# Will this change to a Trainium2 kernel pass its check?

The kernel runs 3 model parts in a row (whispe, codegen350, persimmon) on the 8 cores of one Trainium2 chip. It is written with Tile and Bass and kept as a source tree under src/, which a build step joins into one file. The check builds it, runs it in the instruction-level simulator with the race detector on, and compares the outputs with a reference. The source before the change passes.

## The change

~~~diff
--- a/src/common/sems.py
+++ b/src/common/sems.py
@@ -11,7 +11,7 @@
     rq sw t2 r1 rr vt vtt ve
     sq fa fu bc br be bs bu
     f3 y3
-    sent sent_p0 sent_p1 got0 got1 got20 got21 got22 got23 fin
+    sent sent_p0 sent_p1 got0 got0b got1 got20 got21 got22 got23 fin
 """.split()
 REMOTE = """
     hello
--- a/src/main.py
+++ b/src/main.py
@@ -17,7 +17,8 @@
     nc = tc.nc
     with ExitStack() as stack:
         K = Kit(tc, ins, outs, Arena(nc, stack), Sems(tc))
-        K.y0 = nc.dram_tensor("y0_rows", [768, 1024], BF, addr_space="Shared")
+        K.y0 = nc.dram_tensor("y0_rows", [512, 1024], BF, addr_space="Shared")
+        K.y0b = nc.dram_tensor("y0_last", [256, 1024], BF, addr_space="Shared")
         K.y1 = nc.dram_tensor("y1_rows", [512, 1024], BF, addr_space="Shared")
         K.y2 = [nc.dram_tensor(f"y2_cols{n}", [256, 512], BF, addr_space="Shared") for n in range(4)]
         layers(K)
--- a/src/schedule.py
+++ b/src/schedule.py
@@ -74,7 +74,7 @@
         qkv.keep(K, b, x)
 def whispe_rounds(K):
     A = first.HEADS
-    ahead = {(0, 0): (1, 1), (0, 3): (2, 0), (1, 0): (2, 1)}
+    ahead = {(0, 1): (1, 1), (0, 4): (2, 0), (1, 1): (2, 1)}
     for b in range(3):
         for k in range(6):
             attention.piece(K, A, b, b, k)
@@ -83,11 +83,11 @@
             if (b, k) in ahead:
                 r, T = ahead[b, k]
                 attention.score_half(K, A, r, r, T)
-            if (b, k) in ((0, 4), (1, 2)):
+            if (b, k) in ((0, 5), (1, 3)):
                 if b == 0:
                     K.pe.wait_ge(K.sem.colv, 1)
                 attention.maxima_row(K, A, b + 1, b + 1, bank=7)
-            if (b, k) == (1, 4):
+            if (b, k) == (1, 5):
                 tables.turn(K)
             if (b, k) == (2, 2):
                 oproj.turn(K, 0)
@@ -138,9 +138,9 @@
             quadnorm.combine(K, 3)
             norm2.finish(K, 0)
             fuse.chunk(K, 3)
+    quadnorm.turn(K, 3, 0)
     fuse.chunk(K, 4)
     ffn1.down_first(K, 2)
-    quadnorm.turn(K, 3, 0)
     out1.add(K, 1)
     norm2.read(K, 1)
     pieces1(K, 2)
@@ -154,9 +154,9 @@
         ffn1.deal(K, b, n)
 def codegen(K):
     A = second.HEADS
+    quadnorm.turn(K, 4, 1)
     qkv2.project(K, 0)
     qkv2.take(K, 0)
-    quadnorm.turn(K, 4, 1)
     qkv2.rotate(K, 0)
     qkv2.turn_values(K, 0)
     ffn2.up(K, 0, 0)
@@ -171,21 +171,21 @@
     heads2(K, 1)
     out1.send(K, 0)
     out1.send(K, 1)
-    for pair in range(2):
-        ffn2.up(K, 1, pair)
-        ffn2.gelu(K, 1, pair)
-    K.act.preload_act_table_set("exp_and_others")
+    ffn2.up(K, 1, 0)
+    ffn2.gelu(K, 1, 0)
     qkv2.wait_heads(K)
     attention.score_half(K, A, 3, 1, 0)
+    ffn2.up(K, 1, 1)
+    ffn2.gelu(K, 1, 1)
+    K.act.preload_act_table_set("exp_and_others")
+    attention.score_half(K, A, 3, 1, 1)
     ffn2.up(K, 0, 1, tiles=(0,))
-    attention.score_half(K, A, 3, 1, 1)
+    attention.maxima_row(K, A, 3, 1)
     ffn2.up(K, 0, 1, tiles=(1,))
-    attention.maxima_row(K, A, 3, 1)
-    out1.add(K, 2)
     attention.piece(K, A, 3, 1, 0)
     attention.piece(K, A, 3, 1, 1)
     K.pe.wait_ge(K.sem.ge, 18)
-    K.pe.wait_ge(K.sem.yq, 3)
+    K.pe.wait_ge(K.sem.hs, 5)
     attention.score_half(K, A, 4, 0, 0, banks=(0, 6))
     attention.piece(K, A, 3, 1, 2)
     attention.values(K, A, 3, 1, 0)
@@ -196,11 +196,13 @@
     attention.values(K, A, 3, 1, 3)
     ffn2.mixed(K, 1)
     attention.maxima_row(K, A, 4, 0, bank=0)
+    out1.add(K, 2)
     ffn2.down_first(K, 1)
     attention.piece(K, A, 4, 0, 0)
     attention.piece(K, A, 4, 0, 1)
     ffn2.turn_mix(K, 1)
     pieces2(K, 1)
+    K.pool.wait_ge(K.sem.r_p[3][1], exchange.HERE)
     out1.send(K, 2)
     attention.values(K, A, 4, 0, 0)
     attention.values(K, A, 4, 0, 1)
@@ -241,8 +243,7 @@
         if m == 2:
             out2.add(K, 0)
             out2.send(K, 0)
-    K.sp.wait_ge(K.sem.r_h[5], exchange.HERE)
-    landed_rows(K, K.sp, (0, 1, 2), K.sem.got0)
+    landed_rows(K, K.pool, (2,), K.sem.got0b)
     landed_rows(K, K.pool, (3, 4), K.sem.got1)
     for n in range(4):
         for T in range(2):
@@ -273,10 +274,11 @@
     stream.stream(K, first.load("wo0"), loads1.loads(K))
     stream.stream(K, second.load("wq"), loads2.loads(K))
     stream.stream(K, third.load("wu0"), loads3.loads(K))
+    landed_rows(K, K.sp, (0, 1), K.sem.got0)
 def layers(K):
     S, m = K.sem, K.mem
     prelude(K)
-    done = {(S.got0, 1): [K.y0[:, :]], (S.got1, 1): [K.y1[:, :]], **{(S.got2[n], 1): [K.y2[n][:, :]] for n in range(4)}, (S.fin, 2): [*(t[:] for t in m.placed), m.psum[:]]}
+    done = {(S.got0, 1): [K.y0[:, :]], (S.got0b, 1): [K.y0b[:, :]], (S.got1, 1): [K.y1[:, :]], **{(S.got2[n], 1): [K.y2[n][:, :]] for n in range(4)}, (S.fin, 2): [*(t[:] for t in m.placed), m.psum[:]]}
     with K.tc.tile_critical(name="layers", done=done):
         weights(K)
         whispe_heads(K)
@@ -285,7 +287,8 @@
         codegen(K)
         persimmon(K)
         finish(K)
-    K.sp.dma_start(out=K.outs[0][:, :], in_=K.y0[:, :])
+    K.sp.dma_start(out=K.outs[0][0:512, :], in_=K.y0[:, :])
+    K.sp.dma_start(out=K.outs[0][512:768, :], in_=K.y0b[:, :])
     K.sp.dma_start(out=K.outs[1][:, :], in_=K.y1[:, :])
     for n in range(4):
         K.sp.dma_start(out=K.outs[2][:, 512 * n : 512 * n + 512], in_=K.y2[n][:, :])
--- a/src/whispe/out.py
+++ b/src/whispe/out.py
@@ -5,5 +5,5 @@
     K.dve.wait_ge(K.sem.zc, b + 1)
     fold.output_rows(K, b, K.mem.z[:, b, :])
 def send(K, b):
-    fold.send_rows(K, b, K.y0[block(b), :])
+    fold.send_rows(K, b, K.y0[block(b), :] if b < 2 else K.y0b[:, :])
 
~~~

## Review

This read is to show how src/schedule.py orders its first calls: which wait calls stand before and after the score_half and maxima_row calls?

~~~text
$ cat -n src/schedule.py | sed -n '1,80p'
1	from src.codegen350 import config as second
2	from src.codegen350 import ffn as ffn2
3	from src.codegen350 import loads as loads2
4	from src.codegen350 import norm as norm2
5	from src.codegen350 import out as out2
6	from src.codegen350 import qkv as qkv2
7	from src.codegen350 import tables
8	from src.common import attention, consts, exchange, quadnorm, stream, vectors
9	from src.common.exchange import SENT, SHARED
10	from src.persimmon import config as third
11	from src.persimmon import ffn as ffn3
12	from src.persimmon import fuse
13	from src.persimmon import loads as loads3
14	from src.persimmon import norm as norm3
15	from src.persimmon import out as out3
16	from src.whispe import config as first
17	from src.whispe import ffn as ffn1
18	from src.whispe import loads as loads1
19	from src.whispe import norm_in, oproj, qkv
20	from src.whispe import out as out1
21	def prelude(K):
22	    consts.vectors(K)
23	    consts.units(K)
24	    consts.masks(K)
25	    consts.first_columns(K)
26	def whispe_heads(K):
27	    A = first.HEADS
28	    K.act.preload_act_table_set("exp_and_others")
29	    consts.warm(K, 40, 6)
30	    vectors.quad_tables(K)
31	    K.pe.wait_ge(K.sem.tq4, 2)
32	    stats(K, 0)
33	    for i in (0, 1):
34	        norm_in.normalize(K, i)
35	        norm_in.turn(K, i)
36	    consts.warm(K, 12, 6)
37	    stats(K, 1)
38	    norm_in.gain(K, 0)
39	    for i in (2, 3):
40	        norm_in.normalize(K, i)
41	        norm_in.turn(K, i)
42	    stats(K, 2)
43	    qkv.project(K, 0)
44	    norm_in.gain(K, 1)
45	    keep(K, 0)
46	    for i in (4, 5):
47	        norm_in.normalize(K, i)
48	        norm_in.turn(K, i)
49	    qkv.project(K, 1)
50	    norm_in.gain(K, 2)
51	    keep(K, 1)
52	    qkv.project(K, 2)
53	    keep(K, 2)
54	    exchange.hello(K)
55	    tables.widen(K)
56	    K.pe.wait_ge(K.sem.hev, 20)
57	    K.pe.wait_ge(K.sem.hevv, 4)
58	    K.pe.wait_ge(K.sem.qe, 8)
59	    attention.score_half(K, A, 0, 0, 0)
60	    K.pe.wait_ge(K.sem.qe, 9)
61	    consts.warm(K, 8, 4)
62	    attention.score_half(K, A, 0, 0, 1, banks=(4, 6), after=0)
63	    K.pe.wait_ge(K.sem.mx, 2)
64	    consts.warm(K, 14, 0)
65	    attention.maxima_row(K, A, 0, 0)
66	    attention.score_half(K, A, 1, 1, 0)
67	    vectors.later_vectors(K)
68	    K.pe.wait_ge(K.sem.aug, 12)
69	def stats(K, b):
70	    for i in (2 * b, 2 * b + 1):
71	        norm_in.stats(K, i)
72	def keep(K, b):
73	    for x in range(3):
74	        qkv.keep(K, b, x)
75	def whispe_rounds(K):
76	    A = first.HEADS
77	    ahead = {(0, 0): (1, 1), (0, 3): (2, 0), (1, 0): (2, 1)}
78	    for b in range(3):
79	        for k in range(6):
80	            attention.piece(K, A, b, b, k)
~~~

This read is to show the middle of src/schedule.py: in what order do the Whisper rounds and the first feed-forward part issue their calls?

~~~text
$ cat -n src/schedule.py | sed -n '76,155p'
76	    A = first.HEADS
77	    ahead = {(0, 0): (1, 1), (0, 3): (2, 0), (1, 0): (2, 1)}
78	    for b in range(3):
79	        for k in range(6):
80	            attention.piece(K, A, b, b, k)
81	            if k >= 2:
82	                attention.values(K, A, b, b, k - 2)
83	            if (b, k) in ahead:
84	                r, T = ahead[b, k]
85	                attention.score_half(K, A, r, r, T)
86	            if (b, k) in ((0, 4), (1, 2)):
87	                if b == 0:
88	                    K.pe.wait_ge(K.sem.colv, 1)
89	                attention.maxima_row(K, A, b + 1, b + 1, bank=7)
90	            if (b, k) == (1, 4):
91	                tables.turn(K)
92	            if (b, k) == (2, 2):
93	                oproj.turn(K, 0)
94	            if (b, k) == (2, 3):
95	                oproj.project(K, 0)
96	        attention.values(K, A, b, b, 4)
97	        attention.values(K, A, b, b, 5)
98	        if b == 0:
99	            exchange.wait_hello(K)
100	        oproj.deal_mix(K, b)
101	def whispe_ffn(K):
102	    quadnorm.combine(K, 0)
103	    oproj.finish(K, 0)
104	    oproj.turn(K, 1)
105	    quadnorm.turn(K, 0, 0)
106	    oproj.project(K, 1)
107	    quadnorm.combine(K, 1)
108	    oproj.finish(K, 1)
109	    consts.warm(K, 24, 0)
110	    for m in range(4):
111	        ffn1.up(K, 0, m)
112	        if m == 1:
113	            quadnorm.turn(K, 1, 1)
114	            oproj.turn(K, 2)
115	        if m == 2:
116	            oproj.project(K, 2)
117	    ffn1.down_first(K, 0)
118	    quadnorm.combine(K, 2)
119	    oproj.finish(K, 2)
120	    pieces1(K, 0)
121	    deal1(K, 0)
122	    for m in range(4):
123	        ffn1.up(K, 1, m)
124	        if m == 0:
125	            quadnorm.turn(K, 2, 2)
126	        if m % 2:
127	            fuse.chunk(K, m // 2)
128	    ffn1.down_first(K, 1)
129	    fuse.chunk(K, 2)
130	    pieces1(K, 1)
131	    deal1(K, 1)
132	    out1.add(K, 0)
133	    norm2.read(K, 0)
134	    fuse.columns(K)
135	    for m in range(4):
136	        ffn1.up(K, 2, m)
137	        if m == 1:
138	            quadnorm.combine(K, 3)
139	            norm2.finish(K, 0)
140	            fuse.chunk(K, 3)
141	    fuse.chunk(K, 4)
142	    ffn1.down_first(K, 2)
143	    quadnorm.turn(K, 3, 0)
144	    out1.add(K, 1)
145	    norm2.read(K, 1)
146	    pieces1(K, 2)
147	    quadnorm.combine(K, 4)
148	    norm2.finish(K, 1)
149	def pieces1(K, b):
150	    for n, T in ffn1.PIECES:
151	        ffn1.down(K, b, n, T)
152	def deal1(K, b):
153	    for n in range(2):
154	        ffn1.deal(K, b, n)
155	def codegen(K):
~~~

This read is to show the next part of src/schedule.py: where does codegen place its waits?

~~~text
$ cat -n src/schedule.py | sed -n '155,234p'
155	def codegen(K):
156	    A = second.HEADS
157	    qkv2.project(K, 0)
158	    qkv2.take(K, 0)
159	    quadnorm.turn(K, 4, 1)
160	    qkv2.rotate(K, 0)
161	    qkv2.turn_values(K, 0)
162	    ffn2.up(K, 0, 0)
163	    ffn2.gelu(K, 0, 0)
164	    for c in (5, 6, 7):
165	        fuse.chunk(K, c)
166	    K.pool.wait_ge(*quadnorm.arrived(K, 4))
167	    deal1(K, 2)
168	    K.pe.wait_ge(K.sem.rq, 2)
169	    K.pe.wait_ge(K.sem.ve, 1)
170	    consts.warm(K, 16, 2)
171	    heads2(K, 1)
172	    out1.send(K, 0)
173	    out1.send(K, 1)
174	    for pair in range(2):
175	        ffn2.up(K, 1, pair)
176	        ffn2.gelu(K, 1, pair)
177	    K.act.preload_act_table_set("exp_and_others")
178	    qkv2.wait_heads(K)
179	    attention.score_half(K, A, 3, 1, 0)
180	    ffn2.up(K, 0, 1, tiles=(0,))
181	    attention.score_half(K, A, 3, 1, 1)
182	    ffn2.up(K, 0, 1, tiles=(1,))
183	    attention.maxima_row(K, A, 3, 1)
184	    out1.add(K, 2)
185	    attention.piece(K, A, 3, 1, 0)
186	    attention.piece(K, A, 3, 1, 1)
187	    K.pe.wait_ge(K.sem.ge, 18)
188	    K.pe.wait_ge(K.sem.yq, 3)
189	    attention.score_half(K, A, 4, 0, 0, banks=(0, 6))
190	    attention.piece(K, A, 3, 1, 2)
191	    attention.values(K, A, 3, 1, 0)
192	    attention.piece(K, A, 3, 1, 3)
193	    attention.values(K, A, 3, 1, 1)
194	    attention.score_half(K, A, 4, 0, 1, banks=(0, 6))
195	    attention.values(K, A, 3, 1, 2)
196	    attention.values(K, A, 3, 1, 3)
197	    ffn2.mixed(K, 1)
198	    attention.maxima_row(K, A, 4, 0, bank=0)
199	    ffn2.down_first(K, 1)
200	    attention.piece(K, A, 4, 0, 0)
201	    attention.piece(K, A, 4, 0, 1)
202	    ffn2.turn_mix(K, 1)
203	    pieces2(K, 1)
204	    out1.send(K, 2)
205	    attention.values(K, A, 4, 0, 0)
206	    attention.values(K, A, 4, 0, 1)
207	    ffn2.mixed(K, 0)
208	    ffn2.gelu(K, 0, 1)
209	    ffn2.down_first(K, 0)
210	    ffn2.turn_mix(K, 0)
211	    out2.add(K, 1)
212	    norm3.read(K)
213	    for T in range(2):
214	        ffn2.down(K, 0, 0, T)
215	    quadnorm.combine(K, 5)
216	    norm3.finish(K)
217	    ffn2.down(K, 0, 1, 0)
218	    quadnorm.turn(K, 5, 2)
219	    ffn2.down(K, 0, 1, 1)
220	    for n in range(2):
221	        ffn2.deal(K, 0, n)
222	    out2.send(K, 1)
223	def heads2(K, b):
224	    qkv2.project(K, b)
225	    qkv2.take(K, b)
226	    qkv2.rotate(K, b)
227	    qkv2.turn_values(K, b)
228	def pieces2(K, b):
229	    for n in range(2):
230	        for T in range(2):
231	            ffn2.down(K, b, n, T)
232	        ffn2.deal(K, b, n)
233	def persimmon(K):
234	    fuse.bias_rows(K)
~~~

The reads showed that attention.maxima_row is called with bank=7 and bank=0 and score_half with banks=(4, 6) and (0, 6), and that codegen calls out1.add(K, 2) at line 184 before the yq wait at 188, which the change replaces by an hs wait of 5. What waits, banks and tiles does src/common/attention.py give to these functions in its first 80 lines?

~~~text
$ cat -n src/common/attention.py | sed -n '1,80p'
1	from dataclasses import dataclass
2	from src.common.kit import ACT, ALU, AX, BF, block, heads
3	SCALE = 0.125
4	@dataclass(frozen=True)
5	class Attention:
6	    keys: int
7	    causal: bool
8	    piece0: dict
9	    score_banks: tuple
10	    mix_bank: int
11	    def chunks(self, b):
12	        return min(2 * b + 2, self.keys // 128) if self.causal else self.keys // 128
13	    def first(self, b, k):
14	        return max(0, 128 * k - 256 * b) if self.causal else 0
15	def score_half(K, A, r, b, T, banks=None, after=None):
16	    S, m, banks = K.sem, K.mem, banks or A.score_banks
17	    q0 = 256 * b + 128 * T
18	    top = q0 + 128 if A.causal else A.keys
19	    out = [m.bank(banks[h], 2 if A.keys > 512 else 1) for h in range(2)]
20	    K.pe.wait_ge(S.mx, 4 * r + 2 * T if after is None else after)
21	    spans = [(k, min(top, k + 512)) for k in range(0, top, 512)]
22	    for k0, k1 in spans:
23	        for h in range(2):
24	            last = not A.causal and k1 == top
25	            ins = K.pe.matmul(out[h][:, k0:k1], lhsT=m.qn[heads(h), q0 : q0 + 128], rhs=m.kn[heads(h), k0:k1], start=True, stop=not A.causal or k1 < top)
26	            if last:
27	                ins.then_inc(S.sc, 1)
28	    if A.causal:
29	        for h in range(2):
30	            K.pe.matmul(out[h][:, q0:top], lhsT=m.ident[:], rhs=m.mask_qk[:], start=False, stop=True).then_inc(S.sc, 1)
31	    K.dve.wait_ge(S.sc, 4 * r + 2 * T + 2)
32	    width = 1024 if A.keys > 512 else 512
33	    step = (banks[1] - banks[0]) * 512 // width
34	    first = banks[0] * 512 // width
35	    both = m.psum[:].rearrange("q (x k) -> q x k", k=width)[:, first : first + step + 1 : step, 0:top]
36	    K.dve.tensor_reduce(out=m.mcol[:, r % 2, T::2], in_=both, axis=AX.X, op=ALU.max, negate=True).then_inc(S.mx, 2)
37	def maxima_row(K, A, r, b, bank=None):
38	    S, m, n = K.sem, K.mem, A.piece0[r]
39	    out = m.bank(4 + n % 2 if bank is None else bank).bitcast(BF)[64:65, 0:512]
40	    K.pe.wait_ge(S.mx, 4 * r + 4)
41	    if n >= 2 and bank is None:
42	        K.pe.wait_ge(S.ex, n - 1)
43	    for i in range(4):
44	        ins = K.pe.transpose(out[:, 128 * i : 128 * i + 128], m.mcol[:, r % 2, i : i + 1], m.ident[:])
45	    ins.then_inc(S.mr, 1)
46	    K.act.wait_ge(S.mr, r + 1)
47	    K.act.copy(out=m.qa[64:65, :, block(b)], in_=out.rearrange("o (h q) -> o h q", h=2)).then_inc(S.mq, 1)
48	def piece(K, A, r, b, k):
49	    S, m, n, f = K.sem, K.mem, A.piece0[r] + k, A.first(b, k)
50	    bank = m.bank(4 + n % 2)
51	    if k == 0:
52	        K.pe.wait_ge(S.mq, r + 1)
53	    if n >= 2:
54	        K.pe.wait_ge(S.ex, n - 1)
55	    diagonal = A.causal and 128 * k >= 256 * b
56	    K.pe.matmul(bank[:, 0:256], lhsT=m.ident[:], rhs=m.qn[:, 0:256], start=True, stop=True)
57	    for h in range(2):
58	        at = 256 * h + f
59	        ins = K.pe.matmul(bank[:, at : 256 * h + 256], lhsT=m.ka[:, h, 128 * k : 128 * k + 128], rhs=m.qa[:, h, 256 * b + f : 256 * b + 256], start=True, stop=not diagonal)
60	        if diagonal:
61	            ins = K.pe.matmul(bank[:, at : at + 128], lhsT=m.ident[:], rhs=m.mask_kq[:], start=False, stop=True)
62	    ins.then_inc(S.s2, 1)
63	    K.act.wait_ge(S.s2, n + 1)
64	    if n >= 4:
65	        K.act.wait_ge(S.av, n - 3)
66	    both = bank.rearrange("k (h q) -> k h q", h=2)
67	    K.act.activation(out=m.pT[:, n % 4, :, f:256], in_=both[:, :, f:256], func=ACT.Exp, scale=SCALE).then_inc(S.ex, 1)
68	def values(K, A, r, b, k):
69	    S, m, n = K.sem, K.mem, A.piece0[r] + k
70	    bank = m.bank(A.mix_bank)
71	    K.pe.wait_ge(S.ex, n + 1)
72	    if k == 0 and r:
73	        K.pe.wait_ge(S.mix, r)
74	        if r == 4:
75	            K.pe.wait_ge(S.mg, 4)
76	    for T in range(2):
77	        if A.causal and 128 * k >= 256 * b + 128 * (T + 1):
78	            continue
79	        for h in range(2):
80	            ins = K.pe.matmul(
~~~

The schedule shows waits on yq and, in the change, on hs and r_p. Which lines of src/ name the semaphores yq, hs, got0, r_h, r_p and zc, so that writers and waiters are listed?

~~~text
$ grep -rnE '\.(yq|hs|got0|r_h|r_p|zc|mx|rz)\b' src
src/schedule.py:63:    K.pe.wait_ge(K.sem.mx, 2)
src/schedule.py:188:    K.pe.wait_ge(K.sem.yq, 3)
src/schedule.py:244:    K.sp.wait_ge(K.sem.r_h[5], exchange.HERE)
src/schedule.py:245:    landed_rows(K, K.sp, (0, 1, 2), K.sem.got0)
src/schedule.py:279:    done = {(S.got0, 1): [K.y0[:, :]], (S.got1, 1): [K.y1[:, :]], **{(S.got2[n], 1): [K.y2[n][:, :]] for n in range(4)}, (S.fin, 2): [*(t[:] for t in m.placed), m.psum[:]]}
src/common/fold.py:6:        K.pe.wait_ge(S.yq, f)
src/common/fold.py:7:        K.pe.wait_ge(S.hs, f + 3 if f < 3 else f + 2)
src/common/fold.py:11:        K.pe.wait_ge(S.r_p[f][n], HERE)
src/common/fold.py:19:    K.dve.tensor_tensor(out=m.y[:, f, :], in0=m.bank(6)[:, 0:256], in1=residual, op=ALU.add).then_inc(S.yq, 1)
src/common/fold.py:21:    K.pool.wait_ge(K.sem.yq, f + 1)
src/common/quadnorm.py:45:    K.act.copy(out=m.hT[:, q, :], in_=out).then_inc(S.hs, 1)
src/common/quadnorm.py:46:    K.pool.wait_ge(S.hs, q + 1)
src/common/quadnorm.py:47:    gather(K, m.every[:, slot], m.hT[:, q, :], S.r_h[q])
src/common/quadnorm.py:53:    return K.sem.r_h[q], HERE
src/common/attention.py:20:    K.pe.wait_ge(S.mx, 4 * r + 2 * T if after is None else after)
src/common/attention.py:36:    K.dve.tensor_reduce(out=m.mcol[:, r % 2, T::2], in_=both, axis=AX.X, op=ALU.max, negate=True).then_inc(S.mx, 2)
src/common/attention.py:40:    K.pe.wait_ge(S.mx, 4 * r + 4)
src/common/sems.py:34:        self.r_h = [getattr(self, f"r_h{q}") for q in range(6)]
src/common/sems.py:35:        self.r_p = [[getattr(self, f"r_p{f}{n}") for n in range(2)] for f in range(5)]
src/whispe/ffn.py:38:    ffn.deal(K, b, n, mem.pe[:, b, :, half], mem.part[:, b % 2, :, half], S.r_p[b][n], (S.sent_p0, S.sent_p1)[b % 2])
src/whispe/out.py:5:    K.dve.wait_ge(K.sem.zc, b + 1)
src/whispe/oproj.py:20:        K.pe.wait_ge(S.hs, 1)
src/whispe/oproj.py:42:    K.dve.tensor_tensor(out=m.z[:, b, :], in0=out, in1=m.xq[:, b, :], op=ALU.add).then_inc(S.zc, 1)
src/whispe/oproj.py:43:    K.dve.wait_ge(S.zc, b + 1)
src/persimmon/norm.py:4:    K.dve.wait_ge(K.sem.yq, ROWS + 1)
src/persimmon/out.py:10:        K.pe.wait_ge(S.yq, 5)
src/persimmon/out.py:11:        K.pe.wait_ge(S.hs, 6)
src/codegen350/norm.py:3:    K.dve.wait_ge(K.sem.yq, b + 1)
src/codegen350/ffn.py:53:    ffn.deal(K, i, n, mem.pe[:, b, :, half], mem.part[:, b, :, half], S.r_p[i][n], (S.sent_p0, S.sent_p1)[b])
~~~

The change names fold.output_rows and fold.send_rows in src/whispe/out.py. What engine, tile and semaphore does src/common/fold.py use for them?

~~~text
$ cat -n src/common/fold.py | sed -n '1,80p'
1	from src.common.exchange import HERE, place_rows
2	from src.common.kit import ALU, quarter, rows_of
3	def fold(K, f, slot, at):
4	    S, m, out = K.sem, K.mem, K.mem.bank(6)[:, 0:256]
5	    if f:
6	        K.pe.wait_ge(S.yq, f)
7	        K.pe.wait_ge(S.hs, f + 3 if f < 3 else f + 2)
8	    for j in range(4):
9	        K.pe.matmul(out[rows_of(j)], lhsT=m.ones[at : at + 1, 0:32], rhs=m.bd12[at : at + 1, quarter(j)], start=True, stop=False)
10	    for n in range(2):
11	        K.pe.wait_ge(S.r_p[f][n], HERE)
12	        for T in range(2):
13	            for j in (2 * n, 2 * n + 1):
14	                t = K.pe.matmul(out[rows_of(j)], lhsT=m.sel[:, T, :], rhs=m.pe[:, slot, T, quarter(j)], start=False, stop=T == 1)
15	    t.then_inc(S.fo, 1)
16	def output_rows(K, f, residual):
17	    S, m = K.sem, K.mem
18	    K.dve.wait_ge(S.fo, f + 1)
19	    K.dve.tensor_tensor(out=m.y[:, f, :], in0=m.bank(6)[:, 0:256], in1=residual, op=ALU.add).then_inc(S.yq, 1)
20	def send_rows(K, f, dst):
21	    K.pool.wait_ge(K.sem.yq, f + 1)
22	    place_rows(K, dst, K.mem.y[:, f, :], K.sem.r_y[f])
~~~

The schedule shows quadnorm.turn moved ahead of fuse.chunk and of qkv2.project. What banks, waits and increments does src/common/quadnorm.py show?

~~~text
$ cat -n src/common/quadnorm.py | sed -n '1,80p'
1	from src.common.exchange import HERE, gather
2	from src.common.kit import ALU, BF, EPS
3	DV0 = 12
4	def chain_bank(K, q):
5	    return K.mem.bank(7 if q in (0, 2) else 6)
6	def read(K, q, src):
7	    S, st, mv = K.sem, K.mem.stat[:, q, :], K.mem.mv[:, q, :]
8	    K.dve.bn_stats(out=st, in_=src).then_inc(S.dv, 1)
9	    K.dve.wait_ge(S.dv, DV0 + 4 * q + 1)
10	    K.dve.bn_aggr(out=mv, in_=st).then_inc(S.dv, 1)
11	    K.dve.wait_ge(S.dv, DV0 + 4 * q + 2)
12	    K.dve.scalar_tensor_tensor(out=mv[:, 1:2], in0=mv[:, 0:1], scalar=mv[:, 0:1], in1=mv[:, 1:2], op0=ALU.mult, op1=ALU.add).then_inc(S.cmb, 1)
13	def combine(K, q):
14	    S, m = K.sem, K.mem
15	    K.pe.wait_ge(S.cmb, q + 1)
16	    K.pe.matmul(chain_bank(K, q)[:, 256:258], lhsT=m.quad[:].rearrange("k j t -> k (j t)"), rhs=m.mv[:, q, :], start=True, stop=True).then_inc(S.cmo, 1)
17	def finish(K, q, src, gain=None, bias=None):
18	    S, m = K.sem, K.mem
19	    mom = chain_bank(K, q)[:, 256:258]
20	    cent, out, var, rstd = m.cent[:, q % 2, :], m.hq[:, q % 2, :], m.var[:, q : q + 1], m.rstd[:, q : q + 1]
21	    K.dve.wait_ge(S.cmo, q + 1)
22	    K.dve.tensor_scalar(out=var, in0=mom[:, 0:1], scalar1=mom[:, 0:1], scalar2=mom[:, 1:2], op0=ALU.mult, op1=ALU.subtract).then_inc(S.dv, 1)
23	    K.dve.wait_ge(S.dv, DV0 + 4 * q + 3)
24	    K.dve.tensor_scalar(out=var, in0=var, scalar1=-1.0, scalar2=EPS, op0=ALU.mult, op1=ALU.add).then_inc(S.vr, 1)
25	    K.pool.wait_ge(S.vr, q + 1)
26	    K.pool.tensor_tensor(out=rstd, in0=var, in1=m.half[:], op=ALU.pow).then_inc(S.pw, 1)
27	    if gain is not None:
28	        K.dve.scalar_tensor_tensor(out=cent, in0=src, scalar=mom[:, 0:1], in1=gain, op0=ALU.subtract, op1=ALU.mult).then_inc(S.dv, 1)
29	        K.dve.wait_ge(S.dv, DV0 + 4 * q + 4)
30	    K.dve.wait_ge(S.pw, q + 1)
31	    if q >= 2:
32	        K.dve.wait_ge(S.tq, q - 1)
33	    if gain is not None:
34	        K.dve.scalar_tensor_tensor(out=out, in0=cent, scalar=rstd, in1=bias, op0=ALU.mult, op1=ALU.add).then_inc(S.hq, 1)
35	    else:
36	        K.dve.tensor_scalar(out=out, in0=src, scalar1=mom[:, 0:1], scalar2=rstd, op0=ALU.subtract, op1=ALU.mult).then_inc(S.hq, 1)
37	def turn(K, q, slot):
38	    S, m = K.sem, K.mem
39	    out = chain_bank(K, q).bitcast(BF)[:, 640:896]
40	    K.pe.wait_ge(S.hq, q + 1)
41	    for u in range(2):
42	        t = K.pe.transpose(out[:, 128 * u : 128 * u + 128], m.hq[:, q % 2, u:256:2], m.ident[:])
43	    t.then_inc(S.tq, 1)
44	    K.act.wait_ge(S.tq, q + 1)
45	    K.act.copy(out=m.hT[:, q, :], in_=out).then_inc(S.hs, 1)
46	    K.pool.wait_ge(S.hs, q + 1)
47	    gather(K, m.every[:, slot], m.hT[:, q, :], S.r_h[q])
48	def gathered(K, slot, c):
49	    j, u = divmod(c, 2)
50	    at = 32 * (4 * u + j)
51	    return K.mem.every[:, slot, :, at : at + 32]
52	def arrived(K, q):
53	    return K.sem.r_h[q], HERE
~~~

Answered: fold writes bank 6, waits yq and hs, and reads m.pe; turn and combine share bank 6 or 7. Open hazards: bank sharing, pe lifetimes, the r_p wait. The r_p semaphores are passed to the deals at src/whispe/ffn.py line 38 and src/codegen350/ffn.py line 53. Which index i does deal use for b = 1, and which waits do up, gelu and down use there?

~~~text
$ cat -n src/codegen350/ffn.py | sed -n '1,70p'
1	from src.codegen350.config import CHUNKS, HEADS, ROUND, load
2	from src.common import ffn, quadnorm
3	from src.common.attention import mix
4	from src.common.kit import BF, halves_first
5	from src.common.stream import landed
6	NUMBER = {(0, 0): 12, (1, 0): 14, (1, 1): 16, (0, 1): 18}
7	GELUS = {0: (14, 20), 1: (16, 18)}
8	def up(K, b, pair, tiles=(0, 1)):
9	    if (b, pair) == (0, 0):
10	        for j in range(4):
11	            K.pe.wait_ge(*landed(K, load(f"wu{j}")))
12	    for e in tiles:
13	        ffn.up(K, NUMBER[b, pair] + e, 2 * pair + e, K.mem.wu2, CHUNKS, lambda c: quadnorm.gathered(K, b, c))
14	def gelu(K, b, pair):
15	    K.act.wait_ge(K.sem.dn, 12)
16	    for e in range(2):
17	        m = 2 * pair + e
18	        ffn.gelu(K, NUMBER[b, pair] + e, K.mem.colb[:, 2 + e, 2 + pair : 3 + pair], K.mem.hid[:, b, m, :])
19	def turn_mix(K, b):
20	    S, m, r = K.sem, K.mem, ROUND[b]
21	    out = m.bank(HEADS.mix_bank).bitcast(BF)[:, 640:896]
22	    K.pe.wait_ge(S.mix, r + 1)
23	    for T in range(2):
24	        ins = K.pe.transpose(out[:, 128 * T : 128 * T + 128], m.mix[:, r, T, :], m.ident[:])
25	    ins.then_inc(S.mt, 1)
26	    K.act.wait_ge(S.mt, r + 1)
27	    K.act.copy(out=halves_first(m.mixT[:, b, :]), in_=out.rearrange("q (s T p) -> q s T p", s=8, T=2)).then_inc(S.mg, 1)
28	def mixed(K, b):
29	    mix(K, HEADS, ROUND[b], b)
30	def terms(K, b):
31	    return [(K.mem.hid[:, b, k, :], K.mem.wd2[:, k, :]) for k in range(4)], [(K.mem.mixT[:, b, :], K.mem.wo2)]
32	def down_first(K, b):
33	    i, hidden = ROUND[b], terms(K, b)[0]
34	    if i == 3:
35	        for name in ("wo", "wd0", "wd1", "wd2", "wd3"):
36	            K.pe.wait_ge(*landed(K, load(name)))
37	    for pair in range(2):
38	        K.pe.wait_ge(K.sem.ge, GELUS[b][pair])
39	        for T in range(2):
40	            ffn.down(K, i, 0, T, hidden[2 * pair : 2 * pair + 2], start=pair == 0, stop=False)
41	def down(K, b, n, T):
42	    S, mem, i = K.sem, K.mem, ROUND[b]
43	    if (n, T) == (0, 0):
44	        K.pe.wait_ge(S.mg, i + 1)
45	    if (i, n, T) == (3, 1, 0):
46	        K.pe.wait_ge(S.ex, 24)
47	    hidden, mixed_rows = terms(K, b)
48	    ffn.down(K, i, n, T, mixed_rows if n == 0 else hidden + mixed_rows, start=n > 0)
49	    sent = [((S.sent_p0, 64), (S.sent_p1, 32))[b]] if n == 0 else []
50	    ffn.keep(K, i, n, T, mem.part[:, b, T, 512 * n : 512 * n + 512], sent)
51	def deal(K, b, n):
52	    S, mem, i, half = K.sem, K.mem, ROUND[b], slice(512 * n, 512 * n + 512)
53	    ffn.deal(K, i, n, mem.pe[:, b, :, half], mem.part[:, b, :, half], S.r_p[i][n], (S.sent_p0, S.sent_p1)[b])
~~~

Attention takes score_banks and mix_bank from a config object. Which lines of src/ name score_banks, mix_bank, piece0, HEADS or a bank call, so that the sharing of banks 0 to 7 can be listed?

~~~text
$ grep -rnE 'score_banks|mix_bank|piece0|HEADS =|Attention\(|bank\(' src
src/common/arena.py:66:    def bank(self, i, n=1):
src/common/consts.py:54:    out = K.mem.bank(7).bitcast(BF)
src/common/consts.py:61:        K.pe.matmul(K.mem.bank(bank)[:, 0:128], lhsT=K.mem.ident[:], rhs=K.mem.ident[:], start=True, stop=True)
src/common/vectors.py:5:        K.pe.matmul(m.bank(a)[:, 0:256], lhsT=m.spread[rows_of(a)][0:4], rhs=m.vecq[rows_of(a)][0:4], start=True, stop=True).then_inc(S.tp4, 1)
src/common/vectors.py:8:        K.act.copy(out=m.tableq[:, a : a + 2, :], in_=m.bank(a, 2).rearrange("p (a c) -> p a c", a=2)[:, :, 0:256]).then_inc(S.tq4, 1)
src/common/vectors.py:11:    out = m.bank(7).bitcast(BF)
src/common/fold.py:4:    S, m, out = K.sem, K.mem, K.mem.bank(6)[:, 0:256]
src/common/fold.py:19:    K.dve.tensor_tensor(out=m.y[:, f, :], in0=m.bank(6)[:, 0:256], in1=residual, op=ALU.add).then_inc(S.yq, 1)
src/common/quadnorm.py:4:def chain_bank(K, q):
src/common/quadnorm.py:5:    return K.mem.bank(7 if q in (0, 2) else 6)
src/common/quadnorm.py:16:    K.pe.matmul(chain_bank(K, q)[:, 256:258], lhsT=m.quad[:].rearrange("k j t -> k (j t)"), rhs=m.mv[:, q, :], start=True, stop=True).then_inc(S.cmo, 1)
src/common/quadnorm.py:19:    mom = chain_bank(K, q)[:, 256:258]
src/common/quadnorm.py:39:    out = chain_bank(K, q).bitcast(BF)[:, 640:896]
src/common/attention.py:8:    piece0: dict
src/common/attention.py:9:    score_banks: tuple
src/common/attention.py:10:    mix_bank: int
src/common/attention.py:16:    S, m, banks = K.sem, K.mem, banks or A.score_banks
src/common/attention.py:19:    out = [m.bank(banks[h], 2 if A.keys > 512 else 1) for h in range(2)]
src/common/attention.py:38:    S, m, n = K.sem, K.mem, A.piece0[r]
src/common/attention.py:39:    out = m.bank(4 + n % 2 if bank is None else bank).bitcast(BF)[64:65, 0:512]
src/common/attention.py:49:    S, m, n, f = K.sem, K.mem, A.piece0[r] + k, A.first(b, k)
src/common/attention.py:50:    bank = m.bank(4 + n % 2)
src/common/attention.py:69:    S, m, n = K.sem, K.mem, A.piece0[r] + k
src/common/attention.py:70:    bank = m.bank(A.mix_bank)
src/common/attention.py:87:    rows = m.bank(A.mix_bank)[:, 0:260].rearrange("q (g c) -> q g c", g=4)
src/common/attention.py:88:    K.dve.wait_ge(S.av, A.piece0[r] + A.chunks(b))
src/common/ffn.py:4:    return K.mem.bank(t % 4 // 2)[:, 256 * (t % 2) : 256 * (t % 2) + 256]
src/common/ffn.py:22:            K.mem.bank(2 + d % 4), lhsT=l[:, 128 * T : 128 * T + 128], rhs=r[:, 512 * n : 512 * n + 512],
src/common/ffn.py:33:    (K.act.copy if T == 0 else K.dve.tensor_copy)(out=dst, in_=K.mem.bank(2 + d % 4)).then_inc((S.ea, S.ev)[T], 1)
src/whispe/config.py:4:HEADS = Attention(keys=768, causal=False, piece0={0: 0, 1: 6, 2: 12}, score_banks=(0, 2), mix_bank=6)
src/whispe/norm_in.py:23:    return K.mem.bank(2 * (b % 2), 2).bitcast(BF).rearrange("p (c t) -> p c t", c=8)
src/whispe/qkv.py:6:    return K.mem.bank(4 + b % 2)
src/whispe/qkv.py:8:    return K.mem.bank(6 + b % 2)[:, 0:256]
src/whispe/oproj.py:14:    out = quadnorm.chain_bank(K, b).bitcast(BF)[:, 640:896]
src/whispe/oproj.py:28:    S, m, out = K.sem, K.mem, quadnorm.chain_bank(K, b)[:, 0:256]
src/persimmon/fuse.py:33:                    m.bank(n)[32 * g : 32 * g + 32], lhsT=m.bcol[:, c, :], rhs=m.wu3[:, c, 512 * n : 512 * n + 512], start=s == 0, stop=s == 3
src/persimmon/fuse.py:38:        K.act.copy(out=m.brow[:, 512 * n : 512 * n + 512], in_=m.bank(n)).then_inc(S.be, 1)
src/persimmon/fuse.py:40:    S, m, out = K.sem, K.mem, K.mem.bank(7)[:, 0:8]
src/persimmon/out.py:8:    S, m, out = K.sem, K.mem, K.mem.bank(6 + n % 2)[:, 0:128]
src/codegen350/config.py:6:HEADS = Attention(keys=512, causal=True, piece0={3: 18, 4: 22}, score_banks=(2, 3), mix_bank=7)
(48 lines in all)
~~~

Fold 2 reads m.pe, m.sel, m.bd12, m.ones and m.z later than before. Which lines of src/ name pe, z, y, every or part of the memory object?

~~~text
$ grep -rnE '\b(m|mem|K\.mem)\.(pe|z|y|part|every|hT|hq|mv)\b|"(pe|z|y|part|every|hT|hq)"' src
src/common/arena.py:44:    ("mix", [128, 5, 2, 128], BF), ("mixT", [128, 2, 256], BF), ("mixg", [32, 3, 8, 128], BF), ("mixgT", [128, 2, 8, 32], BF), ("xq", [128, 3, 256], BF), ("z", [128, 3, 256], F32),
src/common/arena.py:46:    ("cent", [128, 2, 256], F32), ("hq", [128, 2, 256], BF), ("hT", [128, 6, 256], BF),
src/common/arena.py:47:    ("every", [128, 3, 8, 256], BF), ("hid", [128, 2, 4, 256], BF), ("part", [128, 2, 2, 1024], BF), ("pe", [128, 3, 2, 1024], BF),
src/common/arena.py:48:    ("y", [128, 5, 256], BF), ("y3", [128, 4, 128], BF),
src/common/arena.py:51:E0, _ = lay(E["pe"][2], ("wide", [128, 2, 4, 128], BF))
src/common/fold.py:14:                t = K.pe.matmul(out[rows_of(j)], lhsT=m.sel[:, T, :], rhs=m.pe[:, slot, T, quarter(j)], start=False, stop=T == 1)
src/common/fold.py:19:    K.dve.tensor_tensor(out=m.y[:, f, :], in0=m.bank(6)[:, 0:256], in1=residual, op=ALU.add).then_inc(S.yq, 1)
src/common/fold.py:22:    place_rows(K, dst, K.mem.y[:, f, :], K.sem.r_y[f])
src/common/quadnorm.py:7:    S, st, mv = K.sem, K.mem.stat[:, q, :], K.mem.mv[:, q, :]
src/common/quadnorm.py:16:    K.pe.matmul(chain_bank(K, q)[:, 256:258], lhsT=m.quad[:].rearrange("k j t -> k (j t)"), rhs=m.mv[:, q, :], start=True, stop=True).then_inc(S.cmo, 1)
src/common/quadnorm.py:20:    cent, out, var, rstd = m.cent[:, q % 2, :], m.hq[:, q % 2, :], m.var[:, q : q + 1], m.rstd[:, q : q + 1]
src/common/quadnorm.py:42:        t = K.pe.transpose(out[:, 128 * u : 128 * u + 128], m.hq[:, q % 2, u:256:2], m.ident[:])
src/common/quadnorm.py:45:    K.act.copy(out=m.hT[:, q, :], in_=out).then_inc(S.hs, 1)
src/common/quadnorm.py:47:    gather(K, m.every[:, slot], m.hT[:, q, :], S.r_h[q])
src/common/quadnorm.py:51:    return K.mem.every[:, slot, :, at : at + 32]
src/whispe/ffn.py:35:    ffn.keep(K, b, n, T, mem.part[:, b % 2, T, 512 * n : 512 * n + 512], sent)
src/whispe/ffn.py:38:    ffn.deal(K, b, n, mem.pe[:, b, :, half], mem.part[:, b % 2, :, half], S.r_p[b][n], (S.sent_p0, S.sent_p1)[b % 2])
src/whispe/out.py:6:    fold.output_rows(K, b, K.mem.z[:, b, :])
src/whispe/oproj.py:42:    K.dve.tensor_tensor(out=m.z[:, b, :], in0=out, in1=m.xq[:, b, :], op=ALU.add).then_inc(S.zc, 1)
src/whispe/oproj.py:44:    quadnorm.read(K, b, m.z[:, b, :])
src/whispe/oproj.py:49:    quadnorm.finish(K, b, m.z[:, b, :], m.tableq[:, 0, :], m.tableq[:, 1, :])
src/persimmon/norm.py:5:    quadnorm.read(K, 5, K.mem.y[:, ROWS, :])
src/persimmon/norm.py:8:    quadnorm.finish(K, 5, K.mem.y[:, ROWS, :])
src/persimmon/ffn.py:44:    part = mem.part[:].rearrange("p T a c -> p T (a c)")
src/persimmon/ffn.py:53:    return K.mem.pe[:, 1:3].rearrange("q s T c -> q (s T c)").rearrange("q (n T c) -> q n T c", n=4, T=2)[:, n]
src/persimmon/out.py:19:        K.pe.matmul(out[rows_of(j)], lhsT=m.ident[:, rows_of(src)], rhs=m.y[:, ROWS, quarter(j % 2, 128)], start=False, stop=False)
src/codegen350/norm.py:4:    quadnorm.read(K, 3 + b, K.mem.y[:, b, :])
src/codegen350/norm.py:7:    quadnorm.finish(K, 3 + b, m.y[:, b, :], m.tableq[:, 2, :], m.tableq[:, 3, :])
src/codegen350/ffn.py:50:    ffn.keep(K, i, n, T, mem.part[:, b, T, 512 * n : 512 * n + 512], sent)
src/codegen350/ffn.py:53:    ffn.deal(K, i, n, mem.pe[:, b, :, half], mem.part[:, b, :, half], S.r_p[i][n], (S.sent_p0, S.sent_p1)[b])
src/codegen350/out.py:7:    fold.output_rows(K, f, K.mem.y[:, b, :])
~~~

Answered: deal of b = 1 increments r_p[3], before the new pool wait; fold 2 reads pe slot 2. Maxima row 2 and tables.turn may share bank 7. Which bank and waits does tables.turn use in src/codegen350/tables.py?

~~~text
$ cat -n src/codegen350/tables.py | sed -n '1,26p'
1	from src.codegen350.config import AUG0
2	from src.common.kit import BF
3	def widen(K):
4	    S, m = K.sem, K.mem
5	    K.pool.wait_ge(S.aug, AUG0)
6	    for x, raw in enumerate((m.rcos, m.rsin)):
7	        K.pool.memset(m.wide[:, x], 1.0 - x).then_inc(S.t2, 1)
8	        K.pool.wait_ge(S.t2, x + 1)
9	        for h in range(2):
10	            for e in range(2):
11	                ins = K.pool.tensor_copy(out=m.wide[:, x, :, 64 * h + e : 64 * h + 32 : 2], in_=raw[:])
12	    ins.then_inc(S.t2, 1)
13	def turn(K):
14	    S, m = K.sem, K.mem
15	    out = m.bank(7).bitcast(BF)
16	    K.pe.wait_ge(S.t2, 3)
17	    K.pe.wait_ge(S.mq, 3)
18	    for x in range(2):
19	        for i in range(4):
20	            at = 512 * x + 128 * i
21	            ins = K.pe.transpose(out[:, at : at + 128], m.wide[:, x, i, :], m.ident[:])
22	    ins.then_inc(S.tab, 1)
23	    K.dve.wait_ge(S.tab, 1)
24	    for x, table in enumerate((m.cos, m.sin)):
25	        ins = K.dve.tensor_copy(out=table[:], in_=out[:, 512 * x : 512 * x + 512])
26	    ins.then_inc(S.colv, 1)
~~~

Answered: tables.turn waits for mq 3; ffn piles use bank t % 4 // 2 for up and 2 + d % 4 for down. Score half 3 uses banks 2 and 3. Which waits and counts guard these banks in src/common/ffn.py?

~~~text
$ cat -n src/common/ffn.py | sed -n '1,38p'
1	from src.common.exchange import deal_rows
2	from src.common.kit import ACT, halves_first
3	def slot_of(K, t):
4	    return K.mem.bank(t % 4 // 2)[:, 256 * (t % 2) : 256 * (t % 2) + 256]
5	def up(K, t, m, weight, chunks, rhs):
6	    S = K.sem
7	    if t >= 4 and t % 2 == 0:
8	        K.pe.wait_ge(S.ge, t - 2)
9	    for c in range(chunks):
10	        ins = K.pe.matmul(slot_of(K, t), lhsT=weight[:, c, 128 * m : 128 * m + 128], rhs=rhs(c), start=c == 0, stop=c == chunks - 1)
11	    ins.then_inc(S.up, 1)
12	def gelu(K, t, bias, hid):
13	    K.act.wait_ge(K.sem.up, t + 2 - t % 2)
14	    K.act.activation(out=halves_first(hid), in_=slot_of(K, t), func=ACT.Gelu_apprx_tanh, bias=bias).then_inc(K.sem.ge, 1)
15	def down(K, i, n, T, terms, start=True, stop=True):
16	    S, d = K.sem, 4 * i + 2 * n + T
17	    e = d // 2
18	    if e >= 2 and start:
19	        K.pe.wait_ge((S.ea, S.ev)[T], e - 1)
20	    for k, (l, r) in enumerate(terms):
21	        ins = K.pe.matmul(
22	            K.mem.bank(2 + d % 4), lhsT=l[:, 128 * T : 128 * T + 128], rhs=r[:, 512 * n : 512 * n + 512],
23	            start=start and k == 0, stop=stop and k == len(terms) - 1,
24	        )
25	    if stop:
26	        ins.then_inc(S.dn, 1)
27	def keep(K, i, n, T, dst, sent=()):
28	    S, d = K.sem, 4 * i + 2 * n + T
29	    eng = (K.act, K.dve)[T]
30	    for gate in sent:
31	        eng.wait_ge(*gate)
32	    eng.wait_ge(S.dn, d + 1)
33	    (K.act.copy if T == 0 else K.dve.tensor_copy)(out=dst, in_=K.mem.bank(2 + d % 4)).then_inc((S.ea, S.ev)[T], 1)
34	def deal(K, i, n, dst, src, arrival, sent):
35	    S, e = K.sem, 2 * i + n
36	    K.pool.wait_ge(S.ea, e + 1)
37	    K.pool.wait_ge(S.ev, e + 1)
38	    deal_rows(K, dst, src, arrival, sent)
~~~

How does the check on the changed kernel come out against the traced orders?

## Verdict

1. Fold 2 moves behind both score halves of round 4, which share bank 6. Before, yq 3 freed the bank. Now hs 5 does: it follows hq 5, which follows norm2's read of y behind fold 1. Before fold 2, maxima_row waits for mx 20, so both reductions of bank 6 are over.
2. Fold 2 reads pe slot 2. Deals 3 and 4 write slots 1 and 0. Persimmon's landing takes slots 1 and 2, likely only after r_h[5]; gather 5 follows fold 3, which follows fold 2 on PE.
3. The pool wait on r_p[3][1] stands behind pieces2(K, 1), which deals it on each core, so no cycle.
4. Maxima row 2 and tables.turn share bank 7: turn waits for mq 3.
5. Score halves keep mx waits: 6, 8, 10; maxima rows need 8 and 12, all issued earlier.
6. Turns 3 and 4 move ahead. Bank 6 is apart from banks 2 to 5 of down; slots 0 and 1 of every were read by peers before r_p[0] and r_p[1] arrived.
7. ffn2.up(K, 1, 1) uses bank 0, scores banks 2 and 3; ge 18 frees bank 0.
8. got0 waits behind all loads on SP, got0b on Pool; both are in done.
9. The bank 6 reuse weighs most and is ordered.

Forecast: passes.

## The check

~~~text
tile_stack_whispe_codegen350_persimmon.py: 33 modules, 1374 lines
Relative error of output 0 in the simulator: 3.332e-03
Relative error of output 1 in the simulator: 4.742e-03
Relative error of output 2 in the simulator: 5.692e-03
1 passed
~~~

## What the pass rests on

The check passed with relative errors of 3.332e-03, 4.742e-03 and 5.692e-03, so the forecast held. The order of the two calls that follow ffn2.mixed(K, 1) is swapped: does fold 2 then meet the unfinished reduction of bank 6?

In the changed codegen, attention.maxima_row(K, A, 4, 0, bank=0) makes PE wait for mx 20, hence for the DVE tensor_reduce of score half (4, 0, 1), which reads banks 0 and 6. Fold 2 writes columns 0 to 255 of bank 6 at src/common/fold.py line 9. With out1.add(K, 2) first, its waits (yq 2, hs 5, r_p[2]) and the waits of the values calls on ex say nothing of that reduction, so PE should overwrite bank 6 while DVE may still read it: a data race.

~~~diff
--- a/src/schedule.py
+++ b/src/schedule.py
@@ -195,8 +195,8 @@
     attention.values(K, A, 3, 1, 2)
     attention.values(K, A, 3, 1, 3)
     ffn2.mixed(K, 1)
+    out1.add(K, 2)
     attention.maxima_row(K, A, 4, 0, bank=0)
-    out1.add(K, 2)
     ffn2.down_first(K, 1)
     attention.piece(K, A, 4, 0, 0)
     attention.piece(K, A, 4, 0, 1)
~~~

A data race is likely: RaceCondition on PSUM bank 6 between the PE matmul of fold.py line 9 and the DVE tensor_reduce of attention.py line 36.

~~~text
tile_stack_whispe_codegen350_persimmon.py: 33 modules, 1374 lines
E   concourse.bass_interp.WorkerRaceCondition: Worker process crashed during simulation: 1 (exit code 1), 2 (exit code 1), 3 (exit code 1), 4 (exit code 1), 5 (exit code 1), 6 (exit code 1), 7 (exit code 1), 8 (exit code 1)
E   Worker 1 raised bass_rust.PsumBankConflict: PSUM bank conflict (core 0): DVE READ(banks) and the earlier PE WRITE(banks) both use PSUM bank 6, partitions 0-31, and nothing orders them: the earlier instruction is PE instruction #936 and engine DVE is only synchronized with PE instructions through #929. Two engines may not access one 2048-byte PSUM bank within the same 32-partition quadrant at the same time, reads included and whether or not their bytes overlap (here partitions 0-31 on PE and 0-127 on DVE): the bank is one single-ported RAM per partition and the hardware does not arbitrate. On trn2 the NEFF runs to completion and NRT reports TRAINIUM_NC_ERROR_TYPE_PSUM_COLLISION (NRT_EXEC_COMPLETED_WITH_ERR, code 1004), a colliding read can return corrupted data and a colliding Activation or DVE write is mostly dropped; measured for every pairing of a PE write, an Activation read or write and a DVE read or write in one block, clean across quadrants and across banks. Order the two with a semaphore wait, or put them on different banks. (neuron-cc's scheduler fences such pairs, in a p
E   Prior Instruction I-2113 :  PE Matmult wait:S[hs]>=5 out=[dt.float32@banks_set+3072:[[4096, 32], [1, 256]]] in=[dt.bfloat16@timed_kernel/bd12_135_set:[[1024, 1], [1, 256]], dt.bfloat16@timed_kernel/ones_122_set:[[128, 1], [1, 32]]] start_tensor_calc=True stop_tensor_calc=False tile_size=(32, 32) tile_position=(0, 0)  layer=timed_kernel
E   Current Instruction I-2098 : DVE TensorReduce out=[dt.bfloat16@timed_kernel/mcol_151_set+1:[[8, 128], [2, 2]]] in=[dt.float32@banks_set:[[4096, 128], [3072, 2], [1, 256]]] op=AluOpType.max axis=AxisListType.X negate=True  update:S[mx]+=2 layer=timed_kernel
E   Prior WRITE AP: PhysicalAccessPattern(ap=[[4096, 32], [1, 256]], offset=3072, dtype=dt.float32, dynamic_ap_info=None, memref='banks', memsetref='banks_set', shape_register=None, bass_ap=None)
E   Current READ AP: PhysicalAccessPattern(ap=[[4096, 128], [3072, 2], [1, 256]], offset=0, dtype=dt.float32, dynamic_ap_info=None, memref='banks', memsetref='banks_set', shape_register=None, bass_ap=None)
E   Prior Instruction Traceback:
E     File "test_sim_stack_whispe_codegen350_persimmon.py", line 1161, in test_tile_stack_whispe_codegen350_persimmon
E       _rtest()
E     File "test_sim_stack_whispe_codegen350_persimmon.py", line 867, in test_tile_stack_whispe_codegen350_persimmon
E       _ret = tile_stack_whispe_codegen350_persimmon_kernel(tc, ins, outs)
E     File "src/main.py:24, in tile_stack_whispe_codegen350_persimmon_kernel
E       schedule__layers(K)
E     File "src/schedule.py:287, in schedule__layers
E       schedule__codegen(K)
E     File "src/schedule.py:198, in schedule__codegen
E       whispe_out__add(K, 2)
E     File "src/whispe/out.py:4, in whispe_out__add
E       common_fold__fold(K, b, b, 0)
E     File "src/common/fold.py:9, in common_fold__fold
E       K.pe.matmul(out[common_kit__rows_of(j)], lhsT=m.ones[at : at + 1, 0:32], rhs=m.bd12[at : at + 1, common_kit__quarter(j)], start=True, stop=False)
E   Current Instruction Traceback:
E     File "test_sim_stack_whispe_codegen350_persimmon.py", line 1161, in test_tile_stack_whispe_codegen350_persimmon
E       _rtest()
E     File "test_sim_stack_whispe_codegen350_persimmon.py", line 867, in test_tile_stack_whispe_codegen350_persimmon
E       _ret = tile_stack_whispe_codegen350_persimmon_kernel(tc, ins, outs)
E     File "src/main.py:24, in tile_stack_whispe_codegen350_persimmon_kernel
E       schedule__layers(K)
E     File "src/schedule.py:287, in schedule__layers
E       schedule__codegen(K)
E     File "src/schedule.py:194, in schedule__codegen
E       common_attention__score_half(K, A, 4, 0, 1, banks=(0, 6))
E     File "src/common/attention.py:36, in common_attention__score_half
E       K.dve.tensor_reduce(out=m.mcol[:, r % 2, T::2], in_=both, axis=common_kit__AX.X, op=common_kit__ALU.max, negate=True).then_inc(S.mx, 2)
E   (The other workers' errors are in this exception's `raised`, and on stderr.)
1 failed
~~~

## Why

In the changed src/schedule.py, fold 2 (out1.add(K, 2)) writes PSUM bank 6 after attention.maxima_row(K, A, 4, 0, bank=0). That call makes PE wait for mx 20, so the DVE tensor_reduce of score half (4, 0, 1), which reads banks 0 and 6, is over. With the two calls swapped, the run failed on that reduction and the matmul of fold.py line 9. The runs do not isolate hs 5, the pool wait or the got0 split.

The try slipped on the error's kind: it forecast RaceCondition, but worker 1 raised PsumBankConflict.

In these versions bank 6 held where PE waited for DVE's last read before its next user wrote, on yq 3 with fold 2 first or mx 20 with fold 2 last, and failed with fold 2 between the score halves and the mx 20 wait.

Read before the verdict: src/schedule.py:1-80, src/schedule.py:76-155, src/schedule.py:155-234, src/common/attention.py:1-80, src/common/fold.py:1-80, src/common/quadnorm.py:1-80, src/codegen350/ffn.py:1-70, src/codegen350/tables.py:1-26, src/common/ffn.py:1-38.
